# Will this change to a Trainium2 kernel pass its check?

The kernel runs 3 model parts in a row (unet, mamba780, pythia1b) on the 8 cores of one Trainium2 chip. It is written with Tile and Bass and kept as a source tree under src/, which a build step joins into one file. The check builds it, runs it in the instruction-level simulator with the race detector on, and compares the outputs with a reference. The source before the change passes.

## The change

~~~diff
--- a/src/common/tables.py
+++ b/src/common/tables.py
@@ -1,4 +1,4 @@
-SILU, EXP_LN, EXP, GELU = "silu_and_others", "natural_log_exp_and_others", "exp_and_others", "gelu_apprx_tanh_and_others"
+SILU, EXP_LN, EXP, SQRT, GELU = "silu_and_others", "natural_log_exp_and_others", "exp_and_others", "sqrt_and_others", "gelu_apprx_tanh_and_others"
 def load_table(k, name):
     k.act.preload_act_table_set(name)
 
--- a/src/mamba/output.py
+++ b/src/mamba/output.py
@@ -1,4 +1,4 @@
-from src.common.kernel import ALU, AXIS, BF
+from src.common.kernel import ACT, ALU, AXIS, BF
 from src.common.stream import RING, TURN, ring
 from src.mamba.config import EPS, INNER, LAST
 from src.mamba.plan import L_O
@@ -67,13 +67,14 @@
     pe.matmul(bank_s[:, 0:LAST], s["ones_f"][0:LAST, :], s["dgs"][:]).then_inc(k.sem("mo.pe24"), 1)
     v.wait_ge(k.sem("mo.pe24"), 3)
     v.tensor_scalar(s["rsb"][:], bank_s[:, 0:LAST], 1.0 / INNER, EPS, ALU.mult, ALU.add).then_inc(dv, 1)
-    k.pool.wait_ge(dv, 3)
-    k.pool.tensor_tensor(s["rsb"][:], s["rsb"][:], s["neghalf"][:, 0:LAST], ALU.pow).then_inc(k.sem("mo.pool24"), 1)
-    squares_scale(k)
-    v.wait_ge(k.sem("mo.pool24"), 1)
+    k.act.wait_ge(dv, 3)
+    k.act.activation(s["rsb"][:], s["rsb"][:], ACT.Sqrt).then_inc(k.sem("mo.rs"), 1)
+    v.wait_ge(k.sem("mo.rs"), 1)
+    v.reciprocal(s["rsb"][:], s["rsb"][:]).then_inc(dv, 1)
+    v.wait_ge(dv, 4)
     y = bank[:, 0 : 12 * LAST].rearrange("p (c t) -> p c t", t=LAST)
     v.tensor_tensor(s["xf"][:], y, s["rsb"][:].unsqueeze(1).to_broadcast([128, 12, LAST]), ALU.mult).then_inc(dv, 1)
-    v.wait_ge(dv, 4)
+    v.wait_ge(dv, 5)
     v.wait_ge(k.sem("mo.x"), 4)
     v.tensor_tensor(s["xT"][:, 0:12], s["xf"][:], s["xres"][:], ALU.add).then_inc(dv, 1)
 
--- a/src/pythia/norm.py
+++ b/src/pythia/norm.py
@@ -1,4 +1,4 @@
-from src.common.kernel import ALU
+from src.common.kernel import ACT, ALU
 from src.pythia.config import CH, CHUNKS, EPS, OWN, TOK
 def total(k, src, out):
     order = [*range(OWN), *range(CHUNKS - OWN)]
@@ -8,9 +8,9 @@
 def normalize(k, bank):
     s, v, pe, dv = k.sb, k.dve, k.pe, k.sem("pn.dv")
     x, xf, shape = s["xT"][:, 0:OWN], s["xf"], [128, OWN, TOK]
-    pe.wait_ge(k.sem("mo.dv24"), 5)
+    pe.wait_ge(k.sem("mo.dv24"), 6)
     total(k, x, bank[:, 0:TOK])
-    k.act.wait_ge(k.sem("mo.dv24"), 5)
+    k.act.wait_ge(k.sem("mo.dv24"), 6)
     k.act.copy(s["xT"][:, OWN:CHUNKS], s["xT"][:, 0 : CHUNKS - OWN]).then_inc(k.sem("pn.ac"), 1)
     v.wait_ge(k.sem("pn.pe"), 1)
     v.tensor_scalar(s["lnm"][:], bank[:, 0:TOK], 1.0 / CH, None, ALU.mult).then_inc(dv, 1)
@@ -22,15 +22,17 @@
     total(k, s["xsq"], bank[:, TOK : 2 * TOK])
     v.wait_ge(k.sem("pn.pe"), 2)
     v.tensor_scalar(s["lnr"][:], bank[:, TOK : 2 * TOK], 1.0 / CH, EPS, ALU.mult, ALU.add).then_inc(dv, 1)
-    k.pool.wait_ge(dv, 4)
-    k.pool.tensor_tensor(s["lnr"][:], s["lnr"][:], s["neghalf"][:, 0:TOK], ALU.pow).then_inc(k.sem("pn.pool"), 1)
-    v.wait_ge(k.sem("pn.pool"), 1)
+    k.act.wait_ge(dv, 4)
+    k.act.activation(s["lnr"][:], s["lnr"][:], ACT.Sqrt).then_inc(k.sem("pn.ac"), 1)
+    v.wait_ge(k.sem("pn.ac"), 2)
+    v.reciprocal(s["lnr"][:], s["lnr"][:]).then_inc(dv, 1)
+    v.wait_ge(dv, 5)
     v.tensor_tensor(s["xh"][:], xf[:], s["lnr"][:].unsqueeze(1).to_broadcast(shape), ALU.mult).then_inc(dv, 1)
 def affine(k, i, out):
     s, v, done = k.sb, k.dve, k.sem(("pn.h", "pn.m")[i])
     x, t, h = s["xh"], s["pt1"], s[out]
     v.wait_ge(k.sem("pg.dv"), 4)
-    v.wait_ge(k.sem("pn.dv"), 5)
+    v.wait_ge(k.sem("pn.dv"), 6)
     if i:
         v.wait_ge(k.sem("pn.h"), 4)
     for n, (a, b) in enumerate(((0, OWN), (OWN, CHUNKS))):
--- a/src/schedule.py
+++ b/src/schedule.py
@@ -2,7 +2,7 @@
 from src.common.exchange import PIECES, arrival, on_rank0_wait, sends_done
 from src.common.kernel import BF
 from src.common.warm import warm
-from src.common.tables import EXP, GELU, SILU, load_table
+from src.common.tables import EXP, GELU, SILU, SQRT, load_table
 from src.mamba import conv as m_conv, decay, gate, norm, output as m_output, plan as mamba, prep, proj, rows, ssd
 from src.pythia import attention as p_attention, ffn, norm as p_norm, output as p_output, plan as pythia, prep as p_prep, qkv as p_qkv
 from src.unet import attention, conv, load, output, plan as unet
@@ -17,7 +17,6 @@
     prep.masks(k)
     conv.block1(k)
     load.late_dmas(k)
-    load.vectors(k)
     k.act.wait_ge(arrival(k, 0, "B"), 16)
     prep.dmas(k)
     warm(k, 12, k.ps[7])
@@ -123,13 +122,15 @@
     p_prep.gains(k)
     warm(k, 12, k.ps[7])
     k.sp.wait_ge(k.sem("un.own"), 16)
-    k.sp.wait_ge(k.sem("mg.r24"), 64)
 def pythia_layer(k, y1):
     b = k.ps
-    load_table(k, EXP)
+    load_table(k, SQRT)
+    k.sp.wait_ge(k.sem("mg.r24"), 64)
     stream.issue(k, pythia.L_PO, pythia.last(k))
     m_output.sum24(k, b[6], b[7])
     p_norm.normalize(k, b[7])
+    load_table(k, EXP)
+    m_output.squares_scale(k)
     rows.partial(k, 0, 2, (b[3], b[4], b[5]))
     rows.partial(k, 1, 1, (b[0], b[1], b[2]))
     k.pe.wait_ge(k.sem("mr.ev"), 3)
@@ -178,12 +179,11 @@
     y1 = k.nc.dram_tensor("y1_rows", [384, 1536], BF)
     with arena.section(k, "unet"):
         unet_layer(k)
-    with arena.section(k, "mamba", [y0]):
+    with arena.section(k, "mamba", [y0, y1]):
         mamba_layer(k, y0)
-    store(k, 0, y0)
-    with arena.section(k, "pythia", [y1]):
         pythia_layer(k, y1)
     store(k, 1, y1)
+    store(k, 0, y0)
     with arena.section(k, "rows"):
         last_rows(k)
     k.nc.sync.dma_start(out=k.outs[2], in_=k.sb["y2row"][:])
--- a/src/unet/conv.py
+++ b/src/unet/conv.py
@@ -5,7 +5,7 @@
 from src.unet.config import B1, B2, BA, CHUNKS, COL, CUT, G1, G2, GA, S1, S2, ZERO
 from src.unet import load
 from src.unet.plan import L_C1, L_C2
-def convolve(k, c, w, first, g, wide, fold):
+def convolve(k, c, w, first, g, wide, fold, between=None):
     pe, cv = k.pe, k.sem("un.cv")
     def taps(chunks, a, b, begin, end):
         for j in range(3):
@@ -22,6 +22,8 @@
     taps((8, 9), 0, 512, False, False)
     pe.wait_ge(arrival(k, c, "B"), 16)
     taps(range(8), 256, 512, False, True).then_inc(cv, 1)
+    if between:
+        between(k)
     for j in range(3):
         for ch in range(CHUNKS):
             for q in range(4):
@@ -54,7 +56,7 @@
     activate(k, 0, wide, fold, ACT.Silu)
     send(k, 0, "gA", CUT)
 def convolve1(k):
-    convolve(k, 0, k.sb["wc1"], L_C1, k.sb["gA"], k.ps[4], k.ps[5])
+    convolve(k, 0, k.sb["wc1"], L_C1, k.sb["gA"], k.ps[4], k.ps[5], load.vectors)
 def block2(k):
     vec, v, cv = k.sb["vec"], k.dve, k.sem("un.cv")
     wide, fold = k.ps[4][:], k.ps[5][:, 0:128]
~~~

## Review

The diff moves y1 into the mamba arena section, moves squares_scale, load.vectors and the mg.r24 wait, and swaps Pool pow for ACT Sqrt. This look at src/schedule.py, taken from its hunks, asks in which order the engines meet these calls.

~~~text
$ cat -n src/schedule.py | sed -n '1,80p'
1	from src.common import arena, stream
2	from src.common.exchange import PIECES, arrival, on_rank0_wait, sends_done
3	from src.common.kernel import BF
4	from src.common.warm import warm
5	from src.common.tables import EXP, GELU, SILU, load_table
6	from src.mamba import conv as m_conv, decay, gate, norm, output as m_output, plan as mamba, prep, proj, rows, ssd
7	from src.pythia import attention as p_attention, ffn, norm as p_norm, output as p_output, plan as pythia, prep as p_prep, qkv as p_qkv
8	from src.unet import attention, conv, load, output, plan as unet
9	def after_gather(k, n):
10	    k.sp.wait_ge(arrival(k, n, "B"), 16 * (n // 2 + 1))
11	def unet_layer(k):
12	    load.dmas(k)
13	    weights = unet.loads(k)
14	    stream.issue(k, 0, weights[0 : unet.L_C2 + 1])
15	    load.turn(k)
16	    prep.columns_begin(k)
17	    prep.masks(k)
18	    conv.block1(k)
19	    load.late_dmas(k)
20	    load.vectors(k)
21	    k.act.wait_ge(arrival(k, 0, "B"), 16)
22	    prep.dmas(k)
23	    warm(k, 12, k.ps[7])
24	    conv.convolve1(k)
25	    after_gather(k, 0)
26	    stream.issue(k, unet.L_C2 + 1, weights[unet.L_C2 + 1 : unet.L_KS])
27	    conv.block2(k)
28	    after_gather(k, 1)
29	    stream.issue(k, unet.L_KS, weights[unet.L_KS :])
30	    warm(k, 12, k.ps[0])
31	    conv.convolve2(k)
32	    conv.block3(k)
33	    p_prep.dmas(k)
34	    after_gather(k, 2)
35	    stream.issue(k, mamba.L_Z, mamba.loads(k))
36	    stream.issue(k, mamba.L_O, mamba.output_loads(k))
37	    stream.issue(k, pythia.L_KP, pythia.early(k))
38	    prep.columns(k, k.ps[7])
39	    prep.diagonals(k)
40	    warm(k, 14, k.ps[5])
41	    attention.run(k)
42	    conv.send(k, 3, "gB", 256)
43	    prep.gains(k)
44	    prep.repeats(k)
45	    k.pe.wait_ge(k.sem("un.h"), 8)
46	    p_prep.columns(k, k.ps[5])
47	    p_prep.keys(k, (k.ps[0], k.ps[1]))
48	    output.project(k)
49	    warm(k, 16, k.ps[7])
50	def mamba_layer(k, y0):
51	    b = k.ps
52	    after_gather(k, 4)
53	    stream.issue(k, pythia.L_K, pythia.resident(k, "kqvp"))
54	    stream.issue(k, pythia.L_UP0, pythia.up(k, 0))
55	    stream.issue(k, pythia.L_UP1, pythia.up(k, 1))
56	    k.pe.wait_ge(k.sem("pk.ac"), 6)
57	    output.turn_rows(k)
58	    norm.squares(k)
59	    proj.begin(k)
60	    proj.dt(k, b[0])
61	    norm.sums(k, b[7])
62	    proj.channels(k, b[3], 384)
63	    proj.channels(k, b[1], 768)
64	    decay.steps(k, b[0])
65	    decay.cumulate(k, b[0])
66	    decay.fades(k, 0, b[7])
67	    proj.channels(k, b[2], 896)
68	    decay.fades(k, 1, b[0])
69	    norm.spread(k, b[6])
70	    m_conv.pad(k)
71	    for x in (2, 0, 1):
72	        m_conv.scale(k, x)
73	    proj.channels(k, b[4], 512)
74	    decay.fades(k, 2, b[7])
75	    proj.channels(k, b[5], 640)
76	    decay.fades(k, 3, b[0])
77	    for x in (3, 4):
78	        m_conv.scale(k, x)
79	    m_conv.taps(k, 0)
80	    decay.fades(k, 4, b[7])
~~~

Lines 1-80 gave the call order up to decay.fades at line 80: load.vectors stands at line 20, before prep.dmas at 22 and convolve1 at 24. The mamba end and the sections were not in that range. This look at the next lines of src/schedule.py asks what stands before pythia_layer.

~~~text
$ cat -n src/schedule.py | sed -n '81,160p'
81	    m_conv.taps(k, 1)
82	    proj.gate(k, b[6], 2, "mn.dv", 2)
83	    gate.copy_z(k, 2, b[6])
84	    k.pool.wait_ge(k.sem("mj.pe"), 4)
85	    rows.residual(k)
86	    got = output.send_rows(k, y0)
87	    rows.repeat(k)
88	    for x in (2, 3, 4):
89	        m_conv.taps(k, x)
90	    load_table(k, SILU)
91	    for x in range(5):
92	        m_conv.activate(k, x)
93	    ssd.link(k, b[7])
94	    proj.gate(k, b[6], 1, "mg.z", 1)
95	    gate.copy_z(k, 1, b[6])
96	    ssd.turn(k)
97	    ssd.values(k)
98	    k.pe.wait_ge(k.sem("mf.ac"), 16)
99	    proj.gate(k, b[6], 0, "mg.z", 2)
100	    gate.copy_z(k, 0, b[6])
101	    gate.silu(k, 2)
102	    k.pe.wait_ge(k.sem("mf.ac"), 18)
103	    ssd.states(k, b[7], b[0])
104	    for c in (1, 0):
105	        gate.silu(k, c)
106	    ssd.inside(k, 2, b[4])
107	    ssd.carried(k, 2, b[7])
108	    gate.gate(k, 2, b[4])
109	    ssd.inside(k, 1, b[5])
110	    ssd.carried_pe(k, 1, b[0])
111	    ssd.inside(k, 0, b[3])
112	    gate.turn(k, 2, b[6])
113	    ssd.carried_dve(k, 1, b[0])
114	    m_output.partial24(k, b[7])
115	    k.pe.wait_ge(k.sem("mg.t"), 2)
116	    k.pe.wait_ge(k.sem("ms.dv"), 13)
117	    m_output.residual(k, b[4], b[6], b[0])
118	    for c, bank, out in ((1, b[5], b[1]), (0, b[3], b[2])):
119	        gate.gate(k, c, bank)
120	        gate.turn(k, c, out)
121	    on_rank0_wait(k, "un.rows", got)
122	    rows.squares_send(k)
123	    p_prep.gains(k)
124	    warm(k, 12, k.ps[7])
125	    k.sp.wait_ge(k.sem("un.own"), 16)
126	    k.sp.wait_ge(k.sem("mg.r24"), 64)
127	def pythia_layer(k, y1):
128	    b = k.ps
129	    load_table(k, EXP)
130	    stream.issue(k, pythia.L_PO, pythia.last(k))
131	    m_output.sum24(k, b[6], b[7])
132	    p_norm.normalize(k, b[7])
133	    rows.partial(k, 0, 2, (b[3], b[4], b[5]))
134	    rows.partial(k, 1, 1, (b[0], b[1], b[2]))
135	    k.pe.wait_ge(k.sem("mr.ev"), 3)
136	    rows.partial(k, 2, 0, (b[3], b[4], b[5]))
137	    p_norm.affine(k, 0, "ha")
138	    p_norm.affine(k, 1, "hm")
139	    p_output.begin(k)
140	    p_qkv.project(k, 0, b[7])
141	    k.pe.wait_ge(k.sem("mr.ev"), 6)
142	    p_qkv.project(k, 1, b[0])
143	    p_qkv.project(k, 2, b[1])
144	    p_qkv.finish(k, (b[7], b[0], b[1]), b[2])
145	    p_attention.scores(k, b[2], b[0])
146	    p_attention.softmax(k, b[0])
147	    ffn.up(k, b[6], range(0, 4))
148	    k.pe.wait_ge(k.sem("pq.dv"), 4)
149	    p_attention.turn(k, b[1], b[2])
150	    p_attention.mix(k, b[7])
151	    ffn.up(k, b[6], range(4, 8))
152	    load_table(k, GELU)
153	    ffn.gelu(k, b[6])
154	    k.pe.wait_ge(k.sem("mr.ev"), 9)
155	    rows.finish(k, (b[3], b[4], b[5]))
156	    p_output.partial(k, b[0])
157	    got = rows.send(k, y1)
158	    p_output.send(k, b[0])
159	    k.sp.wait_ge(k.sem("mo.own"), 16 * 9)
160	    on_rank0_wait(k, "mo.rows", got)
~~~

The diff passes a second y tensor to arena.section in src/schedule.py and drops the pythia section. This grep over src asks where arena.section and the section names are defined and used.

~~~text
$ grep -rnE 'arena|section|"pythia"|"mamba"' src
src/mamba/plan.py:2:from src.common.arena import pack
src/pythia/plan.py:1:from src.common.arena import pack
src/schedule.py:1:from src.common import arena, stream
src/schedule.py:173:    arena.place(k, unet.PLAN)
src/schedule.py:174:    arena.place(k, mamba.PLAN)
src/schedule.py:175:    arena.place(k, pythia.PLAN)
src/schedule.py:176:    arena.banks(k)
src/schedule.py:179:    with arena.section(k, "unet"):
src/schedule.py:181:    with arena.section(k, "mamba", [y0]):
src/schedule.py:184:    with arena.section(k, "pythia", [y1]):
src/schedule.py:187:    with arena.section(k, "rows"):
src/common/arena.py:27:def section(k, name, dram=()):
src/build.py:3:The modules import each other as usual, by full path: "from src.common.arena import place", "from src.common import arena".
~~~

The lines showed the mg.r24 wait at 126 and squares_send at 122, before stream.issue at 130; the section calls stand at schedule.py 179-187, and section is defined at src/common/arena.py:27. Reading that file asks what a section does at its exit with the listed DRAM tensors, and whether the tiles of the plans named at 173-175 may share bytes.

~~~text
$ cat -n src/common/arena.py | sed -n '1,60p'
1	from contextlib import contextmanager
2	from src.common.kernel import BF, F32, P
3	BASE, END = 16512, 229344
4	SIZES = dict(CONST=8192, UW=33280, UG=23040, UA=19968, MO=9216, PK=49152, MA=27648, MW=29568, YT=7680, SPARE=4960)
5	START, _at = {}, BASE
6	for _name, _size in SIZES.items():
7	    START[_name] = _at
8	    _at += _size
9	assert _at <= END, _at
10	def pack(region, byte, tensors):
11	    rows = []
12	    for name, shape, dtype in tensors:
13	        size = 2 if dtype == BF else 4
14	        for n in shape[1:]:
15	            size *= n
16	        rows.append((name, shape, dtype, region, byte))
17	        byte += (size + 31) // 32 * 32
18	    assert byte <= SIZES[region], (region, name, byte)
19	    return rows
20	def place(k, plan):
21	    for name, shape, dtype, region, byte in plan:
22	        k.sb[name] = k.nc.alloc_sbuf_tensor_at(name, list(shape), dtype, offset=START[region] + byte)
23	def banks(k):
24	    for i in range(8):
25	        k.ps[i] = k.nc.alloc_psum_tensor(f"bank{i}", [P, 512], F32)
26	@contextmanager
27	def section(k, name, dram=()):
28	    k.sb.touched, k.ps.touched, done = frozenset(), frozenset(), {}
29	    with k.tc.tile_critical(name=name, done=done):
30	        yield
31	        fins = {k.sem(f"{name}.{e}"): eng for e, eng in (("pe", k.pe), ("act", k.act), ("dve", k.dve), ("pool", k.pool), ("sp", k.sp))}
32	        tiles = [t[:] for t in (*(k.sb[n] for n in sorted(k.sb.touched)), *(k.ps[i] for i in sorted(k.ps.touched)), *dram)]
33	        for fin, eng in fins.items():
34	            eng.nop().then_inc(fin, 1)
35	            done[(fin, 1)] = tiles
~~~

The earlier lines showed m_output.sum24 called with banks 6 and 7 at schedule.py:131, but not its body. Reading src/mamba/output.py around the diff's hunk asks which semaphores its dv, pool24 and mo.x counts meet, and where residual and squares_scale stand.

~~~text
$ cat -n src/mamba/output.py | sed -n '1,80p'
1	from src.common.kernel import ALU, AXIS, BF
2	from src.common.stream import RING, TURN, ring
3	from src.mamba.config import EPS, INNER, LAST
4	from src.mamba.plan import L_O
5	def residual(k, bank_a, bank_b, bank_c):
6	    s, pe, a = k.sb, k.pe, k.act
7	    wide, fold, eye, x = bank_a[:].bitcast(BF), bank_b[:].bitcast(BF), s["eye_bf"], s["xrow"]
8	    for ch in range(10):
9	        dst = wide[0:LAST, 128 * ch : 128 * ch + 128] if ch < 8 else fold[0:LAST, 128 * (ch - 8) : 128 * (ch - 7)]
10	        mm = pe.transpose(dst, s["yT"][:, ch, 384 - LAST : 384], eye[:])
11	    mm.then_inc(k.sem("mo.xp"), 1)
12	    by = x[:, 0:1280].rearrange("p (r q) -> p r q", q=160)
13	    a.wait_ge(k.sem("mo.xp"), 1)
14	    a.copy(by[:, :, 0:128], wide[0:LAST, 0:1024].rearrange("p (r q) -> p r q", q=128))
15	    for h in range(2):
16	        a.copy(by[:, :, 128 + h : 160 : 2], fold[0:LAST, 128 * h : 128 * h + 128].rearrange("p (r c) -> p r c", r=8)).then_inc(k.sem("mo.x"), 1)
17	    a.wait_ge(k.sem("mo.x"), 2)
18	    a.copy(x[:, 1280:1536], x[:, 0:256]).then_inc(k.sem("mo.x"), 1)
19	    turned = bank_c[:].bitcast(BF)[:, 0 : 12 * LAST]
20	    pe.wait_ge(k.sem("mo.x"), 3)
21	    for ch in range(12):
22	        mm = pe.transpose(turned[:, LAST * ch : LAST * ch + LAST], x[:, 128 * ch : 128 * ch + 128], eye[0:LAST, 0:LAST])
23	    mm.then_inc(k.sem("mo.xp"), 1)
24	    a.wait_ge(k.sem("mo.xp"), 2)
25	    a.copy(s["xres"][:].rearrange("p c t -> p (c t)"), turned).then_inc(k.sem("mo.x"), 1)
26	def scale(k, out, sums, dv, value, pool):
27	    v = k.dve
28	    v.tensor_reduce(out, sums, AXIS.X, ALU.add).then_inc(dv, 1)
29	    v.wait_ge(dv, value - 1)
30	    v.tensor_scalar(out, out, 1.0 / INNER, EPS, ALU.mult, ALU.add).then_inc(dv, 1)
31	    k.pool.wait_ge(dv, value)
32	    k.pool.tensor_tensor(out, out, k.sb["neghalf"][0 : out.shape[0], 0 : out.shape[1]], ALU.pow).then_inc(pool, 1)
33	def partial24(k, bank):
34	    s, pe, a, p = k.sb, k.pe, k.act, k.pool
35	    pe.wait_ge(ring(k, L_O), TURN * (L_O // RING + 1))
36	    pe.wait_ge(k.sem("mg.t"), 1)
37	    for m in range(3):
38	        for n in range(3):
39	            mm = pe.matmul(bank[32 * n : 32 * n + 32, :], s["gT24"][:, m], s["wor"][:, m, 512 * n : 512 * n + 512], start=(m == 0), stop=(m == 2),
40	                           tile_position=(0, 32 * n))
41	    mm.then_inc(k.sem("mo.pe24"), 1)
42	    a.wait_ge(k.sem("mo.pe24"), 1)
43	    a.copy(s["p24"][:], bank[0:96, :]).then_inc(k.sem("mo.p24"), 1)
44	    how = dict(remote_sem=k.sem("mg.r24"), local_sem=k.sem("mg.l"))
45	    p.wait_ge(k.sem("mg.sq"), 1)
46	    p.remote_dma_broadcast_einops(s["ssg24"][:].unsqueeze(2), s["ssq"][128 - LAST : 128, 2:3], repeat="R p i -> S p R i", **how)
47	    p.wait_ge(k.sem("mo.p24"), 1)
48	    for n in range(3):
49	        dst = s["r24"][:, :, 512 * n : 512 * n + 512]
50	        p.remote_dma_broadcast_einops(dst, s["p24"][32 * n : 32 * n + LAST, :], repeat="R (h a) c -> S (R a) h c", sizes={"h": 2}, **how)
51	def squares_scale(k):
52	    k.dve.wait_ge(k.sem("mr.s"), 16)
53	    scale(k, k.sb["rs"][:], k.sb["ssg"][:].rearrange("p r i -> p i r"), k.sem("mr.dv"), 2, k.sem("mr.pool"))
54	def sum24(k, bank, bank_s):
55	    s, pe, v, dv = k.sb, k.pe, k.dve, k.sem("mo.dv24")
56	    pe.wait_ge(k.sem("mg.r24"), 64)
57	    for ch in range(12):
58	        for h in range(2):
59	            mm = pe.matmul(bank[:, LAST * ch : LAST * ch + LAST], s["r24"][:, h, 128 * ch : 128 * ch + 128], s["pick"][0:96, 32 + 24 * h : 56 + 24 * h],
60	                           start=(h == 0), stop=(h == 1))
61	    mm.then_inc(k.sem("mo.pe24"), 1)
62	    v.wait_ge(k.sem("mg.r24"), 64)
63	    v.tensor_reduce(s["rs24"][:], s["ssg24"][:], AXIS.X, ALU.add).then_inc(dv, 1)
64	    v.wait_ge(dv, 1)
65	    v.tensor_scalar(s["dgs"][:], s["eye"][0:LAST, 0:LAST], s["rs24"][:], None, ALU.mult).then_inc(dv, 1)
66	    pe.wait_ge(dv, 2)
67	    pe.matmul(bank_s[:, 0:LAST], s["ones_f"][0:LAST, :], s["dgs"][:]).then_inc(k.sem("mo.pe24"), 1)
68	    v.wait_ge(k.sem("mo.pe24"), 3)
69	    v.tensor_scalar(s["rsb"][:], bank_s[:, 0:LAST], 1.0 / INNER, EPS, ALU.mult, ALU.add).then_inc(dv, 1)
70	    k.pool.wait_ge(dv, 3)
71	    k.pool.tensor_tensor(s["rsb"][:], s["rsb"][:], s["neghalf"][:, 0:LAST], ALU.pow).then_inc(k.sem("mo.pool24"), 1)
72	    squares_scale(k)
73	    v.wait_ge(k.sem("mo.pool24"), 1)
74	    y = bank[:, 0 : 12 * LAST].rearrange("p (c t) -> p c t", t=LAST)
75	    v.tensor_tensor(s["xf"][:], y, s["rsb"][:].unsqueeze(1).to_broadcast([128, 12, LAST]), ALU.mult).then_inc(dv, 1)
76	    v.wait_ge(dv, 4)
77	    v.wait_ge(k.sem("mo.x"), 4)
78	    v.tensor_tensor(s["xT"][:, 0:12], s["xf"][:], s["xres"][:], ALU.add).then_inc(dv, 1)
~~~

Arena lines 20-35 showed fixed SBUF placement and a section exit that reports touched tiles and DRAM tensors, so merging the sections removes an ordering between mamba and pythia accesses to the same bytes. Open hazards: overlapping tiles, shared banks, mo.dv24 and pn.ac counts, queue orders. Following pythia.last and PLAN from schedule.py 130 and 175, which regions do the pythia tiles take?

~~~text
$ cat -n src/pythia/plan.py | sed -n '1,75p'
1	from src.common.arena import pack
2	from src.common.kernel import BF, F32, P
3	from src.mamba.plan import LOADS as MAMBA_LOADS
4	from src.pythia.config import CHUNKS, HEAD, NROWS, OWN, TOK, UP
5	PLAN = pack("PK", 0, [("kT", (P, 2, TOK, 128), BF), ("pwq", (P, CHUNKS, HEAD), BF), ("pwk", (P, CHUNKS, HEAD), BF), ("pwv", (P, CHUNKS, HEAD), BF),
6	                      ("vp", (P, TOK, HEAD), BF)])
7	PLAN += pack("MA", 0, [("kp", (P, TOK, HEAD), BF)])
8	PLAN += pack("UW", 0, [("wup", (P, CHUNKS, 128 * UP), BF)])
9	PLAN += [("wdown", (P, UP, 2048), BF, "MW", 0), ("pwo", (P, 2, 2048), BF, "MW", 32768)]
10	PLAN += pack("SPARE", 3712, [("prow", (NROWS, 128), BF), ("pcol", (P, NROWS), F32), ("rot", (64, 64), BF)])
11	PLAN += pack("UA", 1280, [("y2row", (TOK, 2048), BF)])
12	PLAN += pack("UA", 6400, [
13	    ("xT", (P, CHUNKS, TOK), BF), ("ha", (P, CHUNKS, TOK), BF), ("hm", (P, CHUNKS, TOK), BF), ("pgain", (P, 4, CHUNKS, TOK), BF), ("pt1", (P, CHUNKS, TOK), BF),
14	    ("xf", (P, OWN, TOK), F32), ("xsq", (P, OWN, TOK), BF), ("xh", (P, OWN, TOK), BF), ("rsb", (P, TOK), F32), ("lnm", (P, TOK), F32), ("lnr", (P, TOK), F32),
15	    ("dgs", (TOK, TOK), F32), ("qk", (P, 2, 2, TOK), BF), ("vT", (P, 2, TOK), F32), ("prod", (P, 2, TOK), F32), ("sS", (P, TOK), F32),
16	    ("pe1", (TOK, 130), BF), ("pT", (P, TOK), BF), ("dg2", (TOK, 2, TOK), F32), ("rp", (P, 2, TOK), F32), ("mixT", (P, 2, TOK), BF),
17	    ("upb", (P, UP, TOK), F32), ("hid", (P, UP, TOK), BF), ("eye8", (P, 128), BF)])
18	PLAN += pack("MA", 0, [("rv", (P, 8, 2 * TOK), F32), ("po", (P, CHUNKS, TOK), F32), ("ysl", (P, 2, TOK), F32),
19	                          ("y2s", (TOK, HEAD), BF), ("smx", (TOK, 4), F32)])
20	L_KP, L_K, L_Q, L_V, L_VP, L_UP0, L_UP1, L_PO, L_DN0, L_DN1 = range(MAMBA_LOADS, MAMBA_LOADS + 10)
21	def _thirds(dst, src, cuts):
22	    return [(dst[:, a:b], src[:, a:b]) for a, b in zip(cuts, cuts[1:])]
23	def _rows(x):
24	    return x.rearrange("(k p) n -> p k n", p=128)
25	def early(k):
26	    past = k.ins["pythia1b_k_past"].rearrange("b o s e -> s (b o) e")
27	    return [_thirds(k.sb["kp"], past, (0, 8, 16, 24))]
28	def resident(k, names):
29	    past = k.ins["pythia1b_v_past"].rearrange("b o s e -> s (b o) e")
30	    return [_thirds(k.sb["vp"], past, (0, 8, 16, 24)) if x == "p" else _thirds(k.sb[f"pw{x}"], _rows(k.ins[f"pythia1b_w_{x}"]), (0, 6, 11, 16)) for x in names]
31	def up(k, half):
32	    cuts = (0, 3, 6, 8) if half == 0 else (8, 11, 14, 16)
33	    return [_thirds(k.sb["wup"], _rows(k.ins["pythia1b_w_up"]), cuts)]
34	def last(k):
35	    o, dn = _rows(k.ins["pythia1b_w_o"]), _rows(k.ins["pythia1b_w_down"])
36	    w = k.sb["pwo"]
37	    out = [[(w[:, 0], o[:, 0]), (w[:, 1, 0:1024], o[:, 1, 0:1024]), (w[:, 1, 1024:2048], o[:, 1, 1024:2048])]]
38	    return out + [_thirds(k.sb["wdown"], dn, cuts) for cuts in ((0, 2, 3, 4), (4, 6, 7, 8))]
~~~

For the same overlap hazard, arena lines 3-8 listed the regions, and mamba.PLAN is placed at schedule.py:174. Which offsets do the mamba tiles take, and which of them share a region with the tiles of src/pythia/plan.py?

~~~text
$ cat -n src/mamba/plan.py | sed -n '1,80p'
1	from concourse import bass
2	from src.common.arena import pack
3	from src.common.kernel import BF, F32, P
4	from src.mamba.config import BC, CH, CHUNKS, DT, EXTRA, LAST, MINE, ROWS, U, WIDTH, Z
5	from src.unet.plan import LOADS as UNET_LOADS
6	KC = CHUNKS + EXTRA
7	PLAN = pack("CONST", 4096, [("tri", (P, 128), F32), ("ones_f", (P, 128), F32), ("mask4", (P, 512), BF), ("mask_f", (P, 512), F32)])
8	PLAN += pack("MW", 0, [("win", (P, KC, WIDTH), BF)])
9	PLAN += pack("CONST", 1632, [("tri_bf", (P, 128), BF), ("dah", (P, 18), BF), ("dal", (P, 18), BF), ("gT24", (P, 3, 32), BF)])
10	PLAN += pack("MO", 0, [("wor", (P, 3, CH), BF)])
11	PLAN += pack("UG", 0, [("rx", (ROWS, 3, CH), BF), ("r24", (96, 2, CH), BF), ("link", (P, 384), BF), ("put2", (P, 2, 128), BF), ("pb", (P, 2, CH), BF),
12	                       ("ssg24", (LAST, 8), F32), ("ssg", (P, 8, 3), F32)])
13	PLAN += pack("UG", 9216, [("yb", (P, 3, 512), BF)])
14	PLAN += pack("UG", 15360, [("p24", (96, 512), BF)])
15	PLAN += pack("MA", 7680, [("rb", (P, 3, CH), BF)])
16	PLAN += pack("UA", 6400, [
17	    ("E", (P, 18, 128), BF), ("vald", (P, 3, MINE), BF), ("vald2", (P, 2, MINE), BF), ("S1", (P, MINE), BF), ("S2", (P, MINE), BF),
18	    ("ysum", (P, 2, MINE), F32)])
19	PLAN += pack("UA", 19456, [("wcol", (P, 10), BF), ("pick", (P, 80), BF)])
20	PLAN += pack("UA", 2560, [("xrow", (LAST, CH), BF), ("xres", (P, 12, LAST), BF)])
21	PLAN += pack("MA", 0, [("sq", (P, CHUNKS, 384), BF)])
22	PLAN += pack("MA", 0, [("sz", (P, 3, MINE), BF), ("mg", (P, 3, MINE), BF), ("gT", (P, 3, 384), BF), ("sqj", (P, MINE), BF)])
23	PLAN += pack("MA", 7680, [("Rb", (P, 384), F32), ("uS", (P, 5, 392), BF), ("valT", (P, 3, 384), BF), ("putT", (P, 384), BF), ("getT", (P, 384), BF)])
24	PLAN += pack("MA", 16992, [
25	    ("dg", (P, 20, 128), BF), ("dskip", (P, 3, 128), BF), ("mvrow", (17, 128), BF), ("trow", (4, 640), BF), ("brow3", (1, 18), BF),
26	    ("gcol", (P, 17), F32), ("tapc", (P, 20), F32), ("b18", (P, 18), F32), ("skc", (P, 3), F32), ("rst", (P, 3), F32),
27	    ("dx", (P, 18), F32), ("dl", (P, 18), F32), ("dt", (P, 18), F32), ("da", (P, 18), F32), ("na", (P, 6), F32), ("nrl", (P, 18), F32),
28	    ("tot", (P, 18), F32), ("er", (P, 18), F32), ("de", (P, 18), F32), ("et", (P, 18), F32), ("ssq", (P, 3), F32),
29	    ("rs", (P, 3), F32), ("rs24", (24, 1), F32), ("pickx", (P, 80), F32)])
30	PLAN += pack("UG", 12288, [("pb2", (P, CH), BF)])
31	FIRST = UNET_LOADS
32	L_Z, L_ZX, L_U, L_UX, L_BC, L_BCX, L_DT, L_DTX, L_O = range(FIRST, FIRST + 9)
33	LOADS = FIRST + 9
34	def _rows(dst, src):
35	    by = src.rearrange("(r q) n -> r q n", q=160)
36	    return [(dst[:, 0:8], src.rearrange("(r q) n -> q r n", q=160)[0:128])] + [(dst[:, 8 + h], by[:, 128 + h : 160 : 2]) for h in range(2)]
37	def _extra(dst, src):
38	    last = src[1408:1440].rearrange("(c h) n -> c h n", h=2)
39	    return [(dst[:, 10], src[1280:1408]), (dst[0:96, 11], src[1440:1536]), (dst[0:16, 12:14], last)]
40	def loads(k):
41	    win, w = k.sb["win"], {x: k.ins[f"mamba780_w_{x}"] for x in ("z", "u", "dt")}
42	    mine = w["u"][:, bass.ds(k.rank(k.sp) * MINE, MINE)]
43	    out = []
44	    for at, n, src in ((Z, MINE, w["z"]), (U, MINE, mine), (BC, 256, w["u"][:, 3072:3328]), (DT, 6, w["dt"])):
45	        out += [_rows(win[:, :, at : at + n], src[0:1280]), _extra(win[:, :, at : at + n], src)]
46	    return out
47	def output_loads(k):
48	    by = k.ins["mamba780_w_o"].rearrange("(m p) n -> p m n", p=128)
49	    return [[(k.sb["wor"][:, m], by[:, m]) for m in range(3)]]
50	def vectors(k):
51	    s, ins = k.sb, {x: k.ins[f"mamba780_{x}"] for x in ("g_a", "taps", "dt_bias", "a_log", "skip", "g_o")}
52	    g, r = ins["g_a"], s["mvrow"]
53	    by = g[0:1280].rearrange("(r q) -> r q", q=160)
54	    out = [(r[0:8, :], by[:, 0:128], False)]
55	    out += [(r[8 + h : 9 + h, :].rearrange("o (r c) -> o r c", r=8), by[:, 128 + h : 160 : 2].unsqueeze(0), True) for h in range(2)]
56	    out += [(r[10:11, :], g[1280:1408].unsqueeze(0), False), (r[11:12, 0:96], g[1440:1536].unsqueeze(0), False)]
57	    out += [(r[12 + h : 13 + h, 0:16], g[1408 + h : 1440 : 2].unsqueeze(0), True) for h in range(2)]
58	    out += [(r[14:17, :], ins["g_o"].rearrange("(m p) -> m p", p=128), False)]
59	    mine = ins["taps"][:, bass.ds(k.rank(k.act) * MINE, MINE)]
60	    out += [(s["trow"][:, 0:384], mine, False), (s["trow"][:, 384:640], ins["taps"][:, 3072:3328], False)]
61	    return out + [(s["brow3"][:, 6 * i : 6 * i + 6], ins[x].unsqueeze(0), False) for i, x in enumerate(("dt_bias", "a_log", "skip"))]
~~~

Both plans overlap from UA 6400 (xT on E, xf on vald), at MA 0 (rv on sz), and in MW (wdown on win); within the mamba plan rb lies on Rb at MA 7680. Bank reuse is open too: schedule.py 133-136 give rows.partial banks 3 to 5 and 0 to 2, of which gate.gate and gate.turn use 5, 3, 1 and 2 at 118-120. What does rows.partial wait on before writing them and reading its inputs?

~~~text
$ cat -n src/mamba/rows.py | sed -n '1,75p'
1	from src.common.exchange import to_rank0
2	from src.common.kernel import ACT
3	from src.mamba.config import CH, ROWS
4	SLICES = tuple((i, n) for i in range(3) for n in range(3))
5	def residual(k):
6	    s, p = k.sb, k.pool
7	    p.wait_ge(k.sem("un.y"), 4)
8	    p.remote_dma_broadcast_einops(s["rx"][:, :, 0:1280], s["xt"][:, 0:3], remote_sem=k.sem("mr.x"), local_sem=k.sem("mg.l"), rearrange="R (S a) i c -> S a i (R c)")
9	def repeat(k):
10	    k.pool.wait_ge(k.sem("mr.x"), 16)
11	    k.pool.tensor_copy(k.sb["rx"][:, :, 1280:CH], k.sb["rx"][:, :, 0:256]).then_inc(k.sem("mr.dup"), 1)
12	def squares_send(k):
13	    s = k.sb
14	    k.pool.wait_ge(k.sem("mg.sq"), 3)
15	    k.pool.remote_dma_broadcast_einops(s["ssg"][:], s["ssq"][:], remote_sem=k.sem("mr.s"), local_sem=k.sem("mg.l"), repeat="R p i -> S p R i")
16	def partial(k, j, i, banks):
17	    s, pe, a, p = k.sb, k.pe, k.act, k.pool
18	    pe.wait_ge(k.sem("mg.t"), 4)
19	    for n in range(3):
20	        for m in range(3):
21	            mm = pe.matmul(banks[n][:], s["gT"][:, m, 128 * i : 128 * i + 128], s["wor"][:, m, 512 * n : 512 * n + 512], start=(m == 0), stop=(m == 2))
22	        mm.then_inc(k.sem("mr.pe"), 1)
23	    ev = k.sem("mr.ev")
24	    dst = s["pb"][:, j] if j < 2 else s["pb2"][:]
25	    a.wait_ge(k.sem("mr.pool"), 1)
26	    for n in range(3):
27	        a.wait_ge(k.sem("mr.pe"), 3 * j + n + 1)
28	        a.activation(dst[:, 512 * n : 512 * n + 512], banks[n][:], ACT.Identity, scale=s["rs"][:, i : i + 1]).then_inc(ev, 1)
29	    p.wait_ge(ev, 3 * j + 3)
30	    p.remote_dma_broadcast_einops(s["rb"][:, i], dst, remote_sem=k.sem("mr.r"), local_sem=k.sem("mr.l"), rearrange="R (S a) c -> S (R a) c")
31	def finish(k, banks):
32	    s, pe, a = k.sb, k.pe, k.act
33	    pe.wait_ge(k.sem("mr.r"), 48)
34	    pe.wait_ge(k.sem("mr.dup"), 1)
35	    for g in range(3):
36	        group = [(32 * q, i, slice(512 * n, 512 * n + 512)) for q, (i, n) in enumerate(SLICES[4 * g : 4 * g + 4])]
37	        for at, i, cols in group:
38	            pe.matmul(banks[g][at : at + 32, :], s["pick"][:, 0:32], s["rb"][:, i, cols], start=True, stop=False, tile_position=(0, at))
39	        for at, i, cols in group:
40	            mm = pe.matmul(banks[g][at : at + 32, :], s["eye_bf"][0:ROWS, 0:32], s["rx"][:, i, cols], start=False, stop=True, tile_position=(0, at))
41	        mm.then_inc(k.sem("mr.pe"), 1)
42	    for g in range(3):
43	        rows = 128 if g < 2 else 32
44	        a.wait_ge(k.sem("mr.pe"), 10 + g)
45	        a.copy(s["yb"][0:rows, g], banks[g][0:rows, :]).then_inc(k.sem("mr.y"), 1)
46	def send(k, dram):
47	    out = dram.rearrange("(i s a) c -> i s a c", i=3, s=8)
48	    def moves(r):
49	        return [(out[i, r, :, 512 * n : 512 * n + 512], k.sb["yb"][32 * (x % 4) : 32 * (x % 4) + ROWS, x // 4]) for x, (i, n) in enumerate(SLICES)]
50	    k.pool.wait_ge(k.sem("mr.y"), 3)
51	    k.sp.wait_ge(k.sem("mr.y"), 3)
52	    for dst, src in moves(0):
53	        k.sp.dma_start(out=dst, in_=src).then_inc(k.sem("mo.own"), 16)
54	    return to_rank0(k, moves, "mo.rows")
~~~

The plan offsets left the gate's readers of banks 1, 2, 3, 5 and of sz and mg open, since schedule.py 118-120 makes the last gate.gate and gate.turn calls before the removed section end. Which engine reads those banks in src/mamba/gate.py, and which semaphores does it raise?

~~~text
$ cat -n src/mamba/gate.py | sed -n '1,70p'
1	from src.common.kernel import ACT, ALU, BF
2	from src.mamba.config import MINE
3	def copy_z(k, c, bank):
4	    k.act.wait_ge(k.sem("mj.pe"), 9 - c)
5	    k.act.wait_ge(k.sem("mn.pool"), 1)
6	    k.act.activation(k.sb["sz"][:, c], bank[:, 0:MINE], ACT.Identity, scale=k.sb["rst"][:, c : c + 1]).then_inc(k.sem("mg.z"), 1)
7	def silu(k, c):
8	    k.act.wait_ge(k.sem("mg.z"), 3 - c)
9	    k.act.activation(k.sb["sz"][:, c], k.sb["sz"][:, c], ACT.Silu).then_inc(k.sem("mg.ac"), 1)
10	def gate(k, c, bank):
11	    s, v, a = k.sb, k.dve, k.act
12	    v.wait_ge(k.sem("ms.pe"), 10 - 2 * c)
13	    v.wait_ge(k.sem("mg.ac"), 3 - c)
14	    y = bank[:, 0:MINE]
15	    if c:
16	        v.wait_ge(k.sem("ms.dv"), 14 - c)
17	        v.tensor_tensor(s["ysum"][:, c - 1], y, s["ysum"][:, c - 1], ALU.add).then_inc(k.sem("mg.dv"), 1)
18	        v.wait_ge(k.sem("mg.dv"), 3 - c)
19	        y = s["ysum"][:, c - 1]
20	    v.tensor_tensor(s["mg"][:, c], y, s["sz"][:, c], ALU.mult).then_inc(k.sem("mg.out"), 1)
21	    a.wait_ge(k.sem("mg.out"), 3 - c)
22	    if c < 2:
23	        a.wait_ge(k.sem("mg.sq"), 2 - c)
24	    a.activation(s["sqj"][:], s["mg"][:, c], ACT.Square, accum_out=s["ssq"][:, c : c + 1]).then_inc(k.sem("mg.sq"), 1)
25	def turn(k, c, bank):
26	    s, pe, v, n = k.sb, k.pe, k.dve, 3 - c
27	    b = bank[:].bitcast(BF)
28	    pe.wait_ge(k.sem("mg.out"), n)
29	    for m in range(3):
30	        mm = pe.transpose(b[:, 128 * m : 128 * m + 128], s["mg"][:, c, 128 * m : 128 * m + 128], s["eye_bf"][:])
31	    mm.then_inc(k.sem("mg.pe"), 1)
32	    v.wait_ge(k.sem("mg.pe"), n)
33	    src = b[:, 0:384].rearrange("p (m t) -> p m t", m=3)
34	    gain = s["gcol"][:, 14:17].unsqueeze(2)
35	    if c == 2:
36	        v.tensor_tensor(s["gT24"][:, :, 0:24], src[:, :, 104:128], gain.to_broadcast([128, 3, 24]), ALU.mult).then_inc(k.sem("mg.t"), 1)
37	    v.tensor_tensor(s["gT"][:, :, 128 * c : 128 * c + 128], src, gain.to_broadcast([128, 3, 128]), ALU.mult).then_inc(k.sem("mg.t"), 1)
~~~

Besides the section hazards, the diff delays load.vectors into convolve, between its calls of taps and the loop after them. What does load.vectors put on which engine, with which bank and which waits?

~~~text
$ cat -n src/unet/load.py | sed -n '1,75p'
1	from concourse import bass
2	from src.common.kernel import ALU, BF
3	from src.common.tables import SILU, load_table
4	from src.common.consts import first_table
5	from src.unet.config import COL, POS, S1, TIME, VECTORS, ZERO
6	NV = len(VECTORS)
7	def dmas(k):
8	    s, ins, ld = k.sb, k.ins, k.sem("in.x")
9	    table = k.nc.inline_tensor(first_table(), name="first_table")
10	    k.act.dma_start(out=s["eye"][:], in_=table[:, 0:128]).then_inc(ld, 16)
11	    k.pool.remote_dma_hostgen_rebase()
12	    k.sp.dma_start(out=s["xt"][:], in_=ins["unet_x"].rearrange("(i p) c -> p i c", p=128)).then_inc(ld, 16)
13	    k.sp.dma_start(out=s["groups_f"][:], in_=table[:, 128:640]).then_inc(k.sem("in.g"), 16)
14	    for i, name in enumerate(VECTORS[:2]):
15	        k.act.dma_start(out=s["vrow"][i : i + 1, :], in_=ins[f"unet_{name}"].unsqueeze(0)).then_inc(k.sem("in.v1"), 16)
16	    load_table(k, SILU)
17	    k.act.wait_ge(k.sem("in.g"), 16)
18	    k.act.copy(s["groups"][:], s["groups_f"][:]).then_inc(k.sem("in.grp"), 1)
19	def late_dmas(k):
20	    s, ins, lv = k.sb, k.ins, k.sem("in.v")
21	    for i, name in enumerate(VECTORS[2:], 2):
22	        row = ins[f"unet_{name}"]
23	        row = row if name == "time" else row.unsqueeze(0)
24	        k.act.dma_start(out=s["vrow"][i : i + 1, :], in_=row).then_inc(lv, 16)
25	    odd = k.rank(k.act) % 2
26	    for i, x in enumerate("qk"):
27	        row = ins[f"unet_b_{x}"].unsqueeze(0)
28	        k.act.dma_start(out=s["brow"][2 * i : 2 * i + 1, :], in_=row[:, bass.ds(odd * 192, 128)]).then_inc(lv, 16)
29	        for half in (0, 64):
30	            k.act.dma_start(out=s["brow"][2 * i + 1 : 2 * i + 2, half : half + 64], in_=row[:, 128:192]).then_inc(lv, 16)
31	    row = ins["unet_b_v"].unsqueeze(0)
32	    k.act.dma_start(out=s["brv"][:, 0:128], in_=row[:, bass.ds(odd * 192, 128)]).then_inc(lv, 16)
33	    k.act.dma_start(out=s["brv"][:, 128:160], in_=row[:, bass.ds(odd * 32 + 128, 32)]).then_inc(lv, 16)
34	def four(k, n):
35	    src = k.sb["vrow"][0:n, 128:160].unsqueeze(1).to_broadcast([n, 4, 32])
36	    return k.dve.tensor_copy(k.sb["vrow4"][0:n].rearrange("p (j c) -> p j c", j=4), src)
37	def turn(k):
38	    s, v, pe = k.sb, k.dve, k.pe
39	    ld, dv, tp = k.sem("in.x"), k.sem("in.dv"), k.sem("in.pe")
40	    v.memset(s["ones_bf"][:], 1.0)
41	    v.memset(s["inv64"][:], 1.0 / 64)
42	    v.memset(s["neghalf"][:], -0.5)
43	    v.memset(s["warm"][:], 0.0)
44	    v.memset(s["vec"][:, ZERO, :], 0.0)
45	    for g in ("gA", "gB"):
46	        v.memset(s[g][:, :, COL - 1 : COL], 0.0)
47	        v.memset(s[g][:, :, COL + POS : COL + POS + 1], 0.0)
48	    v.wait_ge(ld, 32)
49	    v.tensor_copy(s["eye_bf"][:], s["eye"][:]).then_inc(dv, 1)
50	    wide, fold, eye = k.ps[0][:].bitcast(BF), k.ps[1][:].bitcast(BF), s["eye_bf"]
51	    pe.wait_ge(dv, 1)
52	    for i in range(4):
53	        pe.transpose(wide[:, 128 * i : 128 * i + 128], s["xt"][:, i, 0:128], eye[:])
54	    for i in range(4):
55	        mm = pe.transpose(fold[32 * i : 32 * i + 32, 0:128], s["xt"][:, i, 128:160], eye[:], tile_position=(0, 32 * i))
56	    mm.then_inc(tp, 1)
57	def first_vectors(k):
58	    s, v, pe, dv, tp = k.sb, k.dve, k.pe, k.sem("in.dv"), k.sem("in.pe")
59	    cols, eye = k.ps[2][:].bitcast(BF), s["eye_bf"]
60	    v.wait_ge(k.sem("in.v1"), 32)
61	    four(k, 2).then_inc(dv, 1)
62	    pe.wait_ge(dv, 2)
63	    pe.transpose(cols[:, 0:2], s["vrow"][0:2, 0:128], eye[0:2, 0:2])
64	    pe.transpose(cols[:, 16:18], s["vrow4"][0:2], eye[0:2, 0:2]).then_inc(tp, 1)
65	    v.wait_ge(tp, 2)
66	    for tile in range(2):
67	        v.tensor_copy(s["vec"][:, 0:2, tile], cols[:, 16 * tile : 16 * tile + 2]).then_inc(dv, 1)
68	def vectors(k):
69	    s, v, pe, dv, tp = k.sb, k.dve, k.pe, k.sem("in.dv"), k.sem("in.pe")
70	    cols, eye = k.ps[2][:].bitcast(BF), s["eye_bf"]
71	    v.wait_ge(k.sem("in.v"), 16 * (NV - 2 + 8))
72	    four(k, NV).then_inc(dv, 1)
73	    pe.wait_ge(dv, 5)
74	    pe.transpose(cols[:, 0:NV], s["vrow"][0:NV, 0:128], eye[0:NV, 0:NV])
75	    pe.transpose(cols[:, 16 : 16 + NV], s["vrow4"][0:NV], eye[0:NV, 0:NV])
~~~

partial waits mg.t 4, which gate.turn raises, and mr.pool 1 before rs; load.vectors uses PE, DVE and bank 2. Arena line 4 and pythia plan line 9 put wdown and pwo past MW's 29568 bytes, into YT, while residual reads yT on PE after partial24. Where does yT lie, and where do the diff's counters occur?

~~~text
$ grep -rnE '"yT"|"YT"|"in\.dv"|"mo\.dv24"|"mo\.pool24"|"mo\.rs"|"pn\.(ac|dv|pool)"|"mg\.r24"|ps\[2\]' src
src/mamba/proj.py:13:            mm = pe.matmul(bank[:, 6 * i : 6 * i + 6], s["yT"][:, ch, 128 * i : 128 * i + 128], s["win"][:, ch, DT:DT_END], start=(ch == 0), stop=(ch == 9))
src/mamba/proj.py:17:        mm = k.pe.matmul(bank[:, 0:384], k.sb["win"][:, ch, first : first + 128], k.sb["yT"][:, ch], start=(ch == 0), stop=(ch == 9))
src/mamba/proj.py:22:        mm = k.pe.matmul(bank[:, 0:384], k.sb["yT"][:, ch, 128 * i : 128 * i + 128], k.sb["win"][:, ch, Z : Z + MINE], start=(ch == 0), stop=(ch == 9))
src/mamba/norm.py:7:    y, sq = k.sb["yT"], k.sb["sq"]
src/mamba/output.py:10:        mm = pe.transpose(dst, s["yT"][:, ch, 384 - LAST : 384], eye[:])
src/mamba/output.py:44:    how = dict(remote_sem=k.sem("mg.r24"), local_sem=k.sem("mg.l"))
src/mamba/output.py:55:    s, pe, v, dv = k.sb, k.pe, k.dve, k.sem("mo.dv24")
src/mamba/output.py:56:    pe.wait_ge(k.sem("mg.r24"), 64)
src/mamba/output.py:62:    v.wait_ge(k.sem("mg.r24"), 64)
src/mamba/output.py:71:    k.pool.tensor_tensor(s["rsb"][:], s["rsb"][:], s["neghalf"][:, 0:LAST], ALU.pow).then_inc(k.sem("mo.pool24"), 1)
src/mamba/output.py:73:    v.wait_ge(k.sem("mo.pool24"), 1)
src/pythia/norm.py:9:    s, v, pe, dv = k.sb, k.dve, k.pe, k.sem("pn.dv")
src/pythia/norm.py:11:    pe.wait_ge(k.sem("mo.dv24"), 5)
src/pythia/norm.py:13:    k.act.wait_ge(k.sem("mo.dv24"), 5)
src/pythia/norm.py:14:    k.act.copy(s["xT"][:, OWN:CHUNKS], s["xT"][:, 0 : CHUNKS - OWN]).then_inc(k.sem("pn.ac"), 1)
src/pythia/norm.py:26:    k.pool.tensor_tensor(s["lnr"][:], s["lnr"][:], s["neghalf"][:, 0:TOK], ALU.pow).then_inc(k.sem("pn.pool"), 1)
src/pythia/norm.py:27:    v.wait_ge(k.sem("pn.pool"), 1)
src/pythia/norm.py:33:    v.wait_ge(k.sem("pn.dv"), 5)
src/pythia/output.py:12:    pe.wait_ge(k.sem("pn.ac"), 1)
src/schedule.py:126:    k.sp.wait_ge(k.sem("mg.r24"), 64)
src/schedule.py:163:    p_output.rows(k, k.ps[2])
src/unet/output.py:10:            mm = pe.matmul(k.ps[2][:, a:b], s["wo"][:, ch, 0:128], g[:, ch, COL + a : COL + b], start=(first and ch == 0), stop=(last and ch == 7), skip_group_check=True)
src/unet/output.py:26:    v.scalar_tensor_tensor(s["x0"][:], k.ps[2][:], vec[:, BO, 0:1], s["xn0"][:], ALU.add, ALU.add).then_inc(y, 1)
src/unet/output.py:30:    gather160(k, 4, s["yT"], 0, s["x0"][:, 0:384], s["x1"], 256)
src/unet/plan.py:55:    ("yT", (P, CHUNKS, 384), BF, "YT", 0),
src/unet/conv.py:61:    v.wait_ge(k.sem("in.dv"), 9)
src/unet/conv.py:69:    convolve(k, 1, k.sb["wc2"], L_C2, k.sb["gB"], k.ps[2], k.ps[3])
src/unet/conv.py:73:    for a, (out, bank, x) in enumerate((("xn0", k.ps[2][:], "x0"), ("xn1", k.ps[3][:, 0:128], "x1"))):
src/unet/load.py:39:    ld, dv, tp = k.sem("in.x"), k.sem("in.dv"), k.sem("in.pe")
src/unet/load.py:58:    s, v, pe, dv, tp = k.sb, k.dve, k.pe, k.sem("in.dv"), k.sem("in.pe")
src/unet/load.py:59:    cols, eye = k.ps[2][:].bitcast(BF), s["eye_bf"]
src/unet/load.py:69:    s, v, pe, dv, tp = k.sb, k.dve, k.pe, k.sem("in.dv"), k.sem("in.pe")
src/unet/load.py:70:    cols, eye = k.ps[2][:].bitcast(BF), s["eye_bf"]
src/unet/qkv.py:39:            mm = k.pe.matmul(k.ps[2][half : half + 64, :], k.sb["wk"][:, ch, 128:192], k.sb["gA"][:, ch, COL : COL + 512],
src/unet/qkv.py:53:    a.wait_ge(k.sem("in.dv"), 9)
src/unet/qkv.py:57:    a.activation(s["ks"][:], k.ps[2][:], ACT.Identity, bias=s["bcol"][:, 3:4]).then_inc(qa, 1)
~~~

The weight DMAs of pythia.last go out through stream.issue at schedule.py:130, and output.py imports RING, TURN and ring from src/common/stream.py. On which engine does issue start a load, and what does it wait for first?

~~~text
$ cat -n src/common/stream.py | sed -n '1,40p'
1	RING = 8
2	TURN = 48
3	def ring(k, i):
4	    return k.sem(f"w{i % RING}")
5	def issue(k, first, loads):
6	    for i, parts in enumerate(loads, first):
7	        assert len(parts) == 3
8	        if i >= RING:
9	            k.sp.wait_ge(ring(k, i), TURN * (i // RING))
10	        for dst, src in parts:
11	            k.sp.dma_start(out=dst, in_=src).then_inc(ring(k, i), 16)
~~~

The grep put yT at YT offset 0 (src/unet/plan.py:55) with its last listed PE read at output.py:10; the mo.dv24, pn.dv and pn.ac waits outside the hunks are consistent. The stream lines showed SP issuing after ring waits. Still unread: the rest of load.vectors and its in.dv increments, conv.block1, and on_rank0_wait. Does the check report the yT overlap as a race?

## Verdict

1. The change merges the mamba and pythia sections, so the exit nops of all five engines (arena.py:31-35) no longer stand between mamba's tiles and pythia's loads.
2. Placement: MW is 29568 bytes and YT follows it (arena.py:4). wdown takes MW 0-32768, pwo starts at 32768 (pythia/plan.py:9). Together they cover yT, placed at YT 0 (unet/plan.py:55), as well as win.
3. SP now issues pythia.last after un.own 16 and mg.r24 64, plus ring waits (stream.py:8-11) that count the stream's own loads.
4. mg.r24 is raised by the broadcasts of partial24 (output.py:44-50), which need mg.sq 1 and mo.p24. win's matmuls stand before partial24 on PE (schedule.py:99, 114), so win is likely covered.
5. residual stands after partial24 on PE (schedule.py:114-117) and transposes yT there (output.py:10). Neither mg.r24 nor a ring count follows from it; mo.xp reaches ACT, not SP. The DMA write into yT is unordered with this read: the hazard fires.
6. Closed: gT and banks 1, 2, 3, 5 by mg.t 4 (rows.py:18); rs by mr.pool (rows.py:25); bank 0 by mo.x 4 through mo.dv24 6; the renumbered mo.dv24 and pn.dv counts match their waits.
7. Open, weighed lighter: the delayed load.vectors, with bank 2 and in.dv 9 (conv.py:61), whose last lines were not read. The yT race weighs most.

Forecast: data race.

## The check

~~~text
tile_stack_unet_mamba780_pythia1b.py: 36 modules, 1783 lines
E   concourse.bass_interp.WorkerRaceCondition: Worker process crashed during simulation: 1 (exit code 1), 2 (exit code 1), 3 (exit code 1), 4 (exit code 1), 5 (exit code 1), 6 (exit code 1), 7 (exit code 1), 8 (exit code 1)
E   Worker 1 raised bass_rust.RaceCondition: Single-core race (core 0)
E   WRITE(timed_kernel/pwo_218) without proper synchronization with prior op READ(timed_kernel/yT_144) which is PE instruction #1039, but this WRITE is only synchronized with PE instructions through #1034. The current op is SDMA packets on HWDGE queue of SP (qSPDynamicHW) engines 0,1,2,3,4,5,6,7,8,9,10,11,12,13,14,15 (#90 on engine 0).
E   Prior Instruction I-2374 :  PE Matmult out=[dt.bfloat16@bank4_set+512:[[1024, 24], [1, 128]]] in=[dt.bfloat16@timed_kernel/eye_bf_97_set:[[128, 128], [1, 128]], dt.bfloat16@timed_kernel/yT_144_set+1896:[[3840, 128], [1, 24]]] start_tensor_calc=True stop_tensor_calc=True is_transpose=True tile_size=(128, 32) tile_position=(0, 0)  layer=timed_kernel
E   Current Instruction I-2708 :  SP DMACopy wait:S[w5]>=144 out=[dt.bfloat16@timed_kernel/pwo_218_set:[[4096, 128], [1, 2048]]] in=[dt.bfloat16@pythia1b_w_o_set:[[2048, 128], [1, 2048]]] queue=qSPDynamicHW mode=Copy oob_is_err=True cce_op=AluOpType.bypass single_packet=False ant_dge_precooked=True  update:S[w5]+=16 layer=timed_kernel
E   Prior READ AP: PhysicalAccessPattern(ap=[[3840, 128], [1, 24]], offset=1896, dtype=dt.bfloat16, dynamic_ap_info=None, memref='timed_kernel/yT_144', memsetref='timed_kernel/yT_144_set', shape_register=None, bass_ap=None)
E   Current WRITE AP: PhysicalAccessPattern(ap=[[4096, 128], [1, 2048]], offset=0, dtype=dt.bfloat16, dynamic_ap_info=None, memref='timed_kernel/pwo_218', memsetref='timed_kernel/pwo_218_set', shape_register=None, bass_ap=None)
E   Shadow view of prior READ:1711
E   Shadow view of current WRITE:1878
E   Prior Instruction Traceback:
E     File "test_sim_stack_unet_mamba780_pythia1b.py", line 1161, in test_tile_stack_unet_mamba780_pythia1b
E       _rtest()
E     File "test_sim_stack_unet_mamba780_pythia1b.py", line 867, in test_tile_stack_unet_mamba780_pythia1b
E       _ret = tile_stack_unet_mamba780_pythia1b_kernel(tc, ins, outs)
E     File "src/main.py:9, in tile_stack_unet_mamba780_pythia1b_kernel
E       schedule__run(common_kernel__Kernel(tc, ins, outs))
E     File "src/schedule.py:183, in schedule__run
E       schedule__mamba_layer(k, y0)
E     File "src/schedule.py:116, in schedule__mamba_layer
E       mamba_output__residual(k, b[4], b[6], b[0])
E     File "src/mamba/output.py:10, in mamba_output__residual
E       mm = pe.transpose(dst, s["yT"][:, ch, 384 - mamba_config__LAST : 384], eye[:])
E   Current Instruction Traceback:
E     File "test_sim_stack_unet_mamba780_pythia1b.py", line 1161, in test_tile_stack_unet_mamba780_pythia1b
E       _rtest()
E     File "test_sim_stack_unet_mamba780_pythia1b.py", line 867, in test_tile_stack_unet_mamba780_pythia1b
E       _ret = tile_stack_unet_mamba780_pythia1b_kernel(tc, ins, outs)
E     File "src/main.py:9, in tile_stack_unet_mamba780_pythia1b_kernel
E       schedule__run(common_kernel__Kernel(tc, ins, outs))
E     File "src/schedule.py:184, in schedule__run
E       schedule__pythia_layer(k, y1)
E     File "src/schedule.py:129, in schedule__pythia_layer
E       common_stream__issue(k, pythia_plan__L_PO, pythia_plan__last(k))
E     File "src/common/stream.py:11, in common_stream__issue
E       k.sp.dma_start(out=dst, in_=src).then_inc(common_stream__ring(k, i), 16)
E   caused by RuntimeError: in instruction I-2708: OpDebugInfo(OpDebugInfoData { op_name: None, tensorizer_id: None, filename: Some("tile_stack_unet_mamba780_pythia1b.py"), lineno: Some(175), bass_funcname: Some("common_stream__issue"), kernel_name: Some("test_tile_stack_unet_mamba780_pythia1b:timed_kernel"), 
E   (The other workers' errors are in this exception's `raised`, and on stderr.)
1 failed
~~~

## Finding the cause

The check reported the race: the pwo DMA of SP instruction I-2708 writes over yT, whose PE read in residual at output.py:10 is #1039, while the write is synchronized with PE only through #1034. pwo runs past YT, since the 7680 bytes of YT end at byte 37248 from the start of MW and pwo ends at 40960. Which tiles are placed in SPARE, MW or YT, and where is win used?

~~~text
$ grep -rnE '"(SPARE|MW|YT)"|"win"|"mo\.xp"' src
src/mamba/proj.py:13:            mm = pe.matmul(bank[:, 6 * i : 6 * i + 6], s["yT"][:, ch, 128 * i : 128 * i + 128], s["win"][:, ch, DT:DT_END], start=(ch == 0), stop=(ch == 9))
src/mamba/proj.py:17:        mm = k.pe.matmul(bank[:, 0:384], k.sb["win"][:, ch, first : first + 128], k.sb["yT"][:, ch], start=(ch == 0), stop=(ch == 9))
src/mamba/proj.py:22:        mm = k.pe.matmul(bank[:, 0:384], k.sb["yT"][:, ch, 128 * i : 128 * i + 128], k.sb["win"][:, ch, Z : Z + MINE], start=(ch == 0), stop=(ch == 9))
src/mamba/output.py:11:    mm.then_inc(k.sem("mo.xp"), 1)
src/mamba/output.py:13:    a.wait_ge(k.sem("mo.xp"), 1)
src/mamba/output.py:23:    mm.then_inc(k.sem("mo.xp"), 1)
src/mamba/output.py:24:    a.wait_ge(k.sem("mo.xp"), 2)
src/mamba/plan.py:8:PLAN += pack("MW", 0, [("win", (P, KC, WIDTH), BF)])
src/mamba/plan.py:41:    win, w = k.sb["win"], {x: k.ins[f"mamba780_w_{x}"] for x in ("z", "u", "dt")}
src/mamba/prep.py:62:        w = s["win"][:, ch, 0:DT_END]
src/mamba/prep.py:68:        w = s["win"][0:rows, ch, 0:DT_END]
src/mamba/prep.py:69:        v.scalar_tensor_tensor(w, s["win"][0:rows, x, 0:DT_END], s["gcol"][0:rows, x : x + 1], w, ALU.mult, ALU.add).then_inc(k.sem("mp.w"), 1)
src/pythia/plan.py:9:PLAN += [("wdown", (P, UP, 2048), BF, "MW", 0), ("pwo", (P, 2, 2048), BF, "MW", 32768)]
src/pythia/plan.py:10:PLAN += pack("SPARE", 3712, [("prow", (NROWS, 128), BF), ("pcol", (P, NROWS), F32), ("rot", (64, 64), BF)])
src/unet/plan.py:55:    ("yT", (P, CHUNKS, 384), BF, "YT", 0),
~~~

The same message leaves open what else the unordered SP write can meet. Reading src/unet/plan.py around line 55, where yT is placed, asks which other tiles lie in the regions after MW and until which bytes.

~~~text
$ cat -n src/unet/plan.py | sed -n '1,75p'
1	from concourse import bass
2	from src.common.kernel import BF, F32, P
3	from src.unet.config import CHUNKS, MINE, PITCH
4	PLAN = [
5	    ("eye", (P, 128), F32, "CONST", 0),
6	    ("groups", (P, 512), BF, "CONST", 512),
7	    ("groups_f", (P, 512), F32, "UA", 14944),
8	    ("eye_bf", (P, 128), BF, "CONST", 2560),
9	    ("ones_bf", (P, 128), BF, "CONST", 2816),
10	    ("wc1", (P, CHUNKS, 3, MINE), BF, "UW", 0),
11	    ("wc2", (P, CHUNKS, 3, MINE), BF, "UW", 9600),
12	    ("wq", (P, CHUNKS, 192), BF, "UW", 19200),
13	    ("wk", (P, CHUNKS, 192), BF, "UW", 23040),
14	    ("wv", (P, CHUNKS, MINE), BF, "UW", 26880),
15	    ("wo", (P, CHUNKS, MINE), BF, "UW", 30080),
16	    ("gA", (P, CHUNKS, PITCH), BF, "UG", 0),
17	    ("gB", (P, CHUNKS, PITCH), BF, "UG", 11520),
18	    ("xt", (P, 4, MINE), BF, "UA", 0),
19	    ("x0", (P, 512), BF, "UA", 1280),
20	    ("x1", (P, 128), BF, "UA", 2304),
21	    ("xn0", (P, 512), F32, "UA", 2560),
22	    ("xn1", (P, 128), F32, "UA", 4608),
23	    ("h0", (P, 512), BF, "UA", 5120),
24	    ("h1", (P, 128), BF, "UA", 6144),
25	    ("vrow", (16, MINE), BF, "UA", 6400),
26	    ("vrow4", (16, 128), BF, "UA", 6720),
27	    ("vec", (P, 11, 2), F32, "UA", 6976),
28	    ("gn_st", (P, 12), F32, "UA", 7072),
29	    ("gn_mv", (P, 4), F32, "UA", 7136),
30	    ("gn_gm", (P, 4), F32, "UA", 7168),
31	    ("gn_hi", (P, 4), BF, "CONST", 1536),
32	    ("gn_lo", (P, 4), BF, "CONST", 1568),
33	    ("gn_ms", (P, 2), F32, "CONST", 1600),
34	    ("gn_sc", (P, 2), F32, "UA", 7200),
35	    ("gn_bi", (P, 2), F32, "UA", 7232),
36	    ("brow", (4, 128), BF, "UA", 7264),
37	    ("brv", (1, MINE), BF, "UA", 7520),
38	    ("bcol", (P, 4), F32, "UA", 7840),
39	    ("bvb", (P, MINE), F32, "UA", 7872),
40	    ("q0", (P, 512), BF, "UA", 8512),
41	    ("k0", (P, 512), BF, "UA", 9536),
42	    ("qs", (P, 256), BF, "UA", 10560),
43	    ("ks", (P, 512), BF, "UA", 11072),
44	    ("v0", (P, 4, MINE), BF, "UA", 12096),
45	    ("negm", (P, 3, 4), BF, "UA", 13376),
46	    ("mrow", (P, 512), BF, "UA", 13408),
47	    ("mrowc", (P, 256), BF, "UA", 14432),
48	    ("rec0", (P, 512), F32, "UA", 14944),
49	    ("rec1", (P, 128), F32, "UA", 16992),
50	    ("inv64", (P, 128), BF, "CONST", 3072),
51	    ("warm", (P, 512), BF, "MA", 26496),
52	    ("neghalf", (P, 128), F32, "CONST", 3456),
53	    ("pt", (P, 2, 4, 512), BF, "UG", 0),
54	    ("ptc", (P, 4, 512), BF, "MA", 12288),
55	    ("yT", (P, CHUNKS, 384), BF, "YT", 0),
56	]
57	L_C1, L_C2, L_Q, L_QS, L_K, L_KS, L_V, L_VS, L_O = 0, 3, 6, 7, 8, 9, 10, 11, 12
58	LOADS = 13
59	def _rows(dst, src):
60	    by = src.rearrange("(r q) n -> r q n", q=160)
61	    return [(dst[:, 0:8], src.rearrange("(r q) n -> q r n", q=160)[0:128])] + [(dst[:, 8 + h], by[:, 128 + h : 160 : 2]) for h in range(2)]
62	def loads(k):
63	    s, w = k.sb, {x: k.ins[f"unet_w_{x}"] for x in ("c1", "c2", "q", "k", "v", "o")}
64	    odd = k.rank(k.sp) % 2
65	    out = [_rows(s[f"w{c}"][:, :, j], w[c][j]) for c in ("c1", "c2") for j in range(3)]
66	    for x in "qk":
67	        out.append(_rows(s[f"w{x}"][:, :, 0:128], w[x][:, bass.ds(odd * 192, 128)]))
68	        out.append(_rows(s[f"w{x}"][:, :, 128:192], w[x][:, 128:192]))
69	    out.append(_rows(s["wv"][:, :, 0:128], w["v"][:, bass.ds(odd * 192, 128)]))
70	    out.append(_rows(s["wv"][:, :, 128:160], w["v"][:, bass.ds(odd * 32 + 128, 32)]))
71	    by = w["o"].rearrange("(k q) n -> q k n", q=320)
72	    last = w["o"].rearrange("(k q) n -> k q n", q=320)[:, 128:192].rearrange("k (x h) n -> k x (h n)", h=2)
73	    wo = s["wo"]
74	    out.append([(wo[:, 0:8:2], by[0:128]), (wo[:, 1:8:2], by[192:320]), (wo[:, 8:10].rearrange("p h n -> p (h n)"), last)])
75	    assert len(out) == LOADS
~~~

The printed race names SP queue packets against PE, and says nothing of the other workers' kinds of error. This grep over check.log asks whether it reports the pair pwo and yT, or another pair as well.

~~~text
$ grep -rnE 'without proper synchronization|raised bass_rust' check.log
510:E   Worker 1 raised bass_rust.RaceCondition: Single-core race (core 0)
511:E   WRITE(timed_kernel/pwo_218) without proper synchronization with prior op READ(timed_kernel/yT_144) which is PE instruction #1039, but this WRITE is only synchronized with PE instructions through #1034. The current op is SDMA packets on HWDGE queue of SP (qSPDynamicHW) engines 0,1,2,3,4,5,6,7,8,9,10,11,12,13,14,
~~~

Each reported pair in check.log is pwo against yT, and the greps list yT alone in YT and no tile of SPARE below 3712, so mo.xp 1 would cover the yT reads. That check ended at its first race; the merged section may hide a second. What does p_output.begin, called at schedule.py:139 before the change, write over mamba tiles, and after which waits?

~~~text
$ cat -n src/pythia/output.py | sed -n '1,60p'
1	from src.common.kernel import ALU, AXIS
2	from src.common.stream import RING, TURN, ring
3	from src.pythia.config import B_DOWN, B_O, CHUNKS, HEAD, TOK, UP
4	from src.pythia.plan import L_DN0, L_DN1, L_PO
5	def begin(k):
6	    k.dve.tensor_scalar(k.sb["eye8"][:], k.sb["eye"][:], 0.125, None, ALU.mult).then_inc(k.sem("po.dv"), 1)
7	    b = k.sb["pcol"]
8	    k.dve.tensor_tensor(b[:, B_O : B_O + 2], b[:, B_O : B_O + 2], b[:, B_DOWN : B_DOWN + 2], ALU.add).then_inc(k.sem("po.dv"), 1)
9	def partial(k, bank):
10	    s, pe = k.sb, k.pe
11	    pe.wait_ge(k.sem("po.dv"), 1)
12	    pe.wait_ge(k.sem("pn.ac"), 1)
13	    pe.matmul(bank[:, 0 : TOK * CHUNKS], s["eye8"][:], s["xT"][:].rearrange("p c t -> p (c t)"), start=True, stop=False, skip_group_check=True)
14	    pe.wait_ge(ring(k, L_PO), TURN * (L_PO // RING + 1))
15	    pe.wait_ge(k.sem("pa.dv"), 11)
16	    for o in range(CHUNKS):
17	        for m in range(2):
18	            pe.matmul(bank[:, TOK * o : TOK * o + TOK], s["pwo"][:, m, 128 * o : 128 * o + 128], s["mixT"][:, m], start=False, stop=False, skip_group_check=True)
19	    for load in (L_DN0, L_DN1):
20	        pe.wait_ge(ring(k, load), TURN * (load // RING + 1))
21	    pe.wait_ge(k.sem("pf.ac"), 1)
22	    for o in range(CHUNKS):
23	        for j in range(UP):
24	            mm = pe.matmul(bank[:, TOK * o : TOK * o + TOK], s["wdown"][:, j, 128 * o : 128 * o + 128], s["hid"][:, j], start=False,
25	                           stop=(j == UP - 1), skip_group_check=True)
26	    mm.then_inc(k.sem("po.pe"), 1)
27	def send(k, bank):
28	    s, v, p, dv = k.sb, k.dve, k.pool, k.sem("po.dv")
29	    v.wait_ge(k.sem("po.pe"), 1)
30	    v.tensor_copy(s["po"][:].rearrange("p c t -> p (c t)"), bank[:, 0 : TOK * CHUNKS]).then_inc(dv, 1)
31	    p.wait_ge(dv, 3)
32	    p.remote_dma_broadcast_einops(s["rv"][:], s["po"][:].rearrange("p c t -> p (c t)"), remote_sem=k.sem("po.r"), local_sem=k.sem("mg.l"),
33	                                  rearrange="R p (S f) -> S p R f")
34	def reduce_dve(k):
35	    s, v, dv = k.sb, k.dve, k.sem("po.dv")
36	    v.wait_ge(k.sem("po.r"), 16)
37	    v.tensor_reduce(s["ysl"][:].rearrange("p m t -> p (m t)"), s["rv"][:].rearrange("p r f -> p f r"), AXIS.X, ALU.add).then_inc(dv, 1)
38	    v.wait_ge(dv, 4)
39	    bias = s["pcol"][:, B_O : B_O + 2].unsqueeze(2).to_broadcast([128, 2, TOK])
40	    v.tensor_tensor(s["ysl"][:], s["ysl"][:], bias, ALU.add).then_inc(dv, 1)
41	def rows(k, bank):
42	    s, pe, v, p, dv = k.sb, k.pe, k.dve, k.pool, k.sem("po.dv")
43	    pe.wait_ge(dv, 5)
44	    for m in range(2):
45	        mm = pe.transpose(bank[0:TOK, 128 * m : 128 * m + 128], s["ysl"][:, m], s["eye"][:])
46	    mm.then_inc(k.sem("po.pe"), 1)
47	    v.wait_ge(k.sem("po.pe"), 2)
48	    v.tensor_copy(s["y2s"][:], bank[0:TOK, 0:HEAD]).then_inc(dv, 1)
49	    p.wait_ge(dv, 6)
50	    p.remote_dma_broadcast_einops(s["y2row"][:], s["y2s"][:], remote_sem=k.sem("po.y"), local_sem=k.sem("mg.l"), repeat="R p c -> S p (R c)")
~~~

yT also occurs in src/mamba/norm.py at line 7, as the grep for yT showed, and that reader was not open. Which engines read yT there, and what do they signal, so that the wdown and pwo writes can be ordered after them?

~~~text
$ cat -n src/mamba/norm.py | sed -n '1,45p'
1	from src.common.exchange import arrival
2	from src.common.kernel import ACT, ALU
3	from src.mamba.config import CH, CHUNKS, EPS
4	GATHER = 4
5	SPLIT = (("mn.sqd", range(0, 6)), ("mn.sqa", range(6, 10)))
6	def squares(k):
7	    y, sq = k.sb["yT"], k.sb["sq"]
8	    for eng in (k.dve, k.act):
9	        for piece, value in (("A", 48), ("F", 96), ("B", 48)):
10	            eng.wait_ge(arrival(k, GATHER, piece), value)
11	    for ch in SPLIT[0][1]:
12	        k.dve.tensor_tensor(sq[:, ch], y[:, ch], y[:, ch], ALU.mult).then_inc(k.sem("mn.sqd"), 1)
13	    for ch in SPLIT[1][1]:
14	        k.act.activation(sq[:, ch], y[:, ch], ACT.Square).then_inc(k.sem("mn.sqa"), 1)
15	def sums(k, bank):
16	    s, pe, v, tp, dv = k.sb, k.pe, k.dve, k.sem("mn.pe"), k.sem("mn.dv")
17	    for name, chunks in SPLIT:
18	        pe.wait_ge(k.sem(name), len(chunks))
19	    for i in range(3):
20	        for ch in range(CHUNKS):
21	            mm = pe.matmul(bank[:, i : i + 1], s["sq"][:, ch, 128 * i : 128 * i + 128], s["wcol"][:, ch : ch + 1], start=(ch == 0), stop=(ch == 9))
22	    mm.then_inc(tp, 1)
23	    v.wait_ge(tp, 1)
24	    v.tensor_scalar(s["rst"][:], bank[:, 0:3], 1.0 / CH, EPS, ALU.mult, ALU.add).then_inc(dv, 1)
25	    k.pool.wait_ge(dv, 1)
26	    k.pool.tensor_tensor(s["rst"][:], s["rst"][:], s["neghalf"][:, 0:3], ALU.pow).then_inc(k.sem("mn.pool"), 1)
27	def spread(k, bank):
28	    s, pe, tp = k.sb, k.pe, k.sem("mn.pe")
29	    pe.wait_ge(k.sem("mn.pool"), 1)
30	    for i in range(3):
31	        mm = pe.matmul(bank[:, 128 * i : 128 * i + 128], s["rst"][:, i : i + 1].to_broadcast([128, 128]), s["eye"][:])
32	    mm.then_inc(tp, 1)
33	    k.dve.wait_ge(tp, 2)
34	    k.dve.tensor_copy(s["Rb"][:], bank[:, 0:384]).then_inc(k.sem("mn.dv"), 1)
~~~

The ssd tiles E, vald, S1 and ysum share bytes with pythia's tiles from UA 6400 on, as the two plans printed, and of their readers only gate.gate, which reads ysum, has been opened. Which engines read them in src/mamba/ssd.py, the module of schedule.py 103-113, and in which order do they finish?

~~~text
$ cat -n src/mamba/ssd.py | sed -n '1,80p'
1	from src.common.kernel import ALU, BF
2	from src.mamba.config import HEAD, HEADS, MINE
3	def heads(ap):
4	    return ap.rearrange("p (h e) -> p h e", h=HEADS)
5	def over(col, c, n):
6	    return col[:, HEADS * c : HEADS * c + HEADS].unsqueeze(2).to_broadcast([128, HEADS, n])
7	def link(k, bank):
8	    s, pe, a, v = k.sb, k.pe, k.act, k.dve
9	    pe.wait_ge(k.sem("mc.ac"), 2)
10	    for c in range(3):
11	        t = slice(128 * c, 128 * c + 128)
12	        mm = pe.matmul(bank[:, t], s["putT"][:, t], s["getT"][:, t])
13	    mm.then_inc(k.sem("ms.pe"), 1)
14	    a.wait_ge(k.sem("ms.pe"), 1)
15	    a.copy(s["link"][:], bank[:, 0:384]).then_inc(k.sem("ms.ac"), 1)
16	    v.wait_ge(k.sem("ms.ac"), 1)
17	    for c in range(3):
18	        v.wait_ge(k.sem("mf.ac"), 6 * c + 6)
19	        e = s["E"][:, 6 * c : 6 * c + 6]
20	        v.tensor_tensor(e, e, s["link"][:, 128 * c : 128 * c + 128].unsqueeze(1).to_broadcast([128, HEADS, 128]), ALU.mult).then_inc(k.sem("ms.dv"), 1)
21	def turn(k):
22	    s, pe, sp = k.sb, k.pe, k.sem("ms.pe")
23	    b4, b5, eye = k.ps[4][:].bitcast(BF), k.ps[5][:].bitcast(BF), s["eye_bf"]
24	    pe.wait_ge(k.sem("mc.ac"), 5)
25	    for c in range(3):
26	        for m in range(3):
27	            dst = (b4[:, 512 * c : 512 * c + 384] if c < 2 else b5[:, 0:384])[:, 128 * m : 128 * m + 128]
28	            mm = pe.transpose(dst, s["valT"][:, m, 128 * c : 128 * c + 128], eye[:])
29	        if c == 1:
30	            mm.then_inc(sp, 1)
31	    for c in range(2):
32	        mm = pe.transpose(b5[:, 512 + 128 * c : 640 + 128 * c], s["putT"][:, 128 * c : 128 * c + 128], eye[:])
33	    mm.then_inc(sp, 1)
34	def values(k):
35	    s, v, a, sp, dv = k.sb, k.dve, k.act, k.sem("ms.pe"), k.sem("ms.dv")
36	    b4, b5 = k.ps[4][:].bitcast(BF), k.ps[5][:].bitcast(BF)
37	    a.wait_ge(sp, 3)
38	    a.copy(s["put2"][:].rearrange("p c n -> p (c n)"), b5[:, 512:768]).then_inc(k.sem("ms.ac"), 1)
39	    v.wait_ge(sp, 2)
40	    for c in range(2):
41	        v.tensor_tensor(heads(s["vald"][:, c]), heads(b4[:, 512 * c : 512 * c + 384]), over(s["dt"], c, HEAD), ALU.mult).then_inc(dv, 1)
42	    v.wait_ge(k.sem("md.ac"), 7)
43	    for c in range(2):
44	        v.wait_ge(dv, 4 + c)
45	        v.tensor_tensor(heads(s["vald2"][:, c]), heads(s["vald"][:, c]), over(s["de"], c, HEAD), ALU.mult).then_inc(dv, 1)
46	    v.wait_ge(k.sem("ms.ac"), 2)
47	    v.tensor_tensor(heads(s["vald"][:, 2]), heads(b5[:, 0:384]), over(s["dt"], 2, HEAD), ALU.mult).then_inc(dv, 1)
48	def states(k, bank1, bank2):
49	    s, pe, v, sp, dv = k.sb, k.pe, k.dve, k.sem("ms.pe"), k.sem("ms.dv")
50	    pe.wait_ge(dv, 7)
51	    pe.wait_ge(k.sem("ms.ac"), 2)
52	    for c, bank in enumerate((bank1, bank2)):
53	        pe.matmul(bank[:, 0:MINE], s["put2"][:, c], s["vald2"][:, c]).then_inc(sp, 1)
54	    v.wait_ge(sp, 4)
55	    v.tensor_copy(s["S1"][:], bank1[:, 0:MINE]).then_inc(dv, 1)
56	    v.tensor_tensor(heads(s["Rb"][:]), heads(bank1[:, 0:MINE]), over(s["et"], 1, HEAD), ALU.mult).then_inc(dv, 1)
57	    v.wait_ge(sp, 5)
58	    v.wait_ge(dv, 10)
59	    v.tensor_tensor(s["S2"][:], s["Rb"][:], bank2[:, 0:MINE], ALU.add).then_inc(dv, 1)
60	def inside(k, c, bank):
61	    s, pe = k.sb, k.pe
62	    pe.wait_ge(k.sem("ms.dv"), 8)
63	    for m in range(3):
64	        pe.matmul(bank[:, 128 * m : 128 * m + 128], s["valT"][:, m, 128 * c : 128 * c + 128], s["dskip"][:, m], start=(m == 0), stop=False, skip_group_check=True)
65	    for h in range(HEADS):
66	        mm = pe.matmul(bank[:, HEAD * h : HEAD * h + HEAD], s["E"][:, 6 * c + h], s["vald"][:, c, HEAD * h : HEAD * h + HEAD],
67	                       start=False, stop=(h == HEADS - 1), skip_group_check=True)
68	    mm.then_inc(k.sem("ms.pe"), 1)
69	def carried_pe(k, c, bank):
70	    k.pe.wait_ge(k.sem("ms.dv"), 11)
71	    k.pe.matmul(bank[:, 0:MINE], k.sb["getT"][:, 128 * c : 128 * c + 128], k.sb["S2" if c == 2 else "S1"][:]).then_inc(k.sem("ms.pe"), 1)
72	def carried_dve(k, c, bank):
73	    k.dve.wait_ge(k.sem("ms.pe"), 11 - 2 * c)
74	    k.dve.tensor_tensor(heads(k.sb["ysum"][:, c - 1]), heads(bank[:, 0:MINE]), over(k.sb["er"], c, HEAD), ALU.mult).then_inc(k.sem("ms.dv"), 1)
75	def carried(k, c, bank):
76	    carried_pe(k, c, bank)
77	    carried_dve(k, c, bank)
~~~

norm.py showed DVE and ACT squaring yT, with PE waiting on mn.sqd and mn.sqa before its sums; ssd.py showed E, vald, S1 and S2 read on PE before partial24, with ysum made on DVE; begin writes eye8 on DVE. These lines gave no second hazard. Does one SP wait on mo.xp order pwo and wdown after the last yT read?

The race is the SP DMA into pwo (I-2708, stream.py:11) against the PE transpose of yT (output.py:10, PE #1039). pwo starts at MW byte 32768 and wdown ends there (pythia/plan.py:9); yT fills YT from MW byte 29568 to 37248 (arena.py:4), so the two weights together cover it. SP waits for mg.r24 64 and the ring. mg.r24 follows from partial24's broadcasts on Pool, and partial24's matmuls precede residual on PE (schedule.py:114-117 of the source before the change), so the detector orders SP only through PE #1034. In the source before the change, the end of the mamba section held the DMAs of pythia.last until the section's final nops, PE's among them. Merging both sections removed that order and left no replacement for the SP queue.

~~~diff
--- a/src/schedule.py
+++ b/src/schedule.py
@@ -126,6 +126,7 @@
     b = k.ps
     load_table(k, SQRT)
     k.sp.wait_ge(k.sem("mg.r24"), 64)
+    k.sp.wait_ge(k.sem("mo.xp"), 1)
     stream.issue(k, pythia.L_PO, pythia.last(k))
     m_output.sum24(k, b[6], b[7])
     p_norm.normalize(k, b[7])
~~~

The check likely passes: mo.xp 1 comes with the last of the ten yT transposes, so pwo and wdown start after them, and PE's residual needs nothing from this SP wait. A second race in the merged section, hidden so far behind the first, remains the main doubt.

~~~text
tile_stack_unet_mamba780_pythia1b.py: 36 modules, 1784 lines
Relative error of output 0 in the simulator: 2.764e-03
Relative error of output 1 in the simulator: 4.705e-03
Relative error of output 2 in the simulator: 5.471e-03
1 passed
~~~

## Why

src/pythia/plan.py places pwo at MW byte 32768, past MW's 29568 bytes, so it overlaps yT in YT. The change put pythia_layer into the mamba section, without the section end that stood between the two. Before pwo's load the SP queue then waited for un.own, mg.r24 and its ring semaphore; mg.r24 comes from partial24's broadcasts, and partial24 stands before residual's yT transposes (src/mamba/output.py:10) on PE. The check reported RaceCondition: the pwo write was synchronized with PE only through #1034, and the yT read was #1039. With one SP wait added, for mo.xp 1, raised by the last of those transposes, the check passed.

Here the pwo load over yT held with a section end or the mo.xp wait between those transposes and the load, and failed with neither.

Read before the verdict: src/schedule.py:1-80, src/schedule.py:81-160, src/common/arena.py:1-60, src/mamba/output.py:1-80, src/pythia/plan.py:1-75, src/mamba/plan.py:1-80, src/mamba/rows.py:1-75, src/mamba/gate.py:1-70, src/unet/load.py:1-75, src/common/stream.py:1-40.
